# Will this change to a Trainium2 kernel pass its check?

The kernel runs 3 model parts in a row (swinl, vae, smol135) on the 8 cores of one Trainium2 chip. It is written with Tile and Bass and kept as a source tree under src/, which a build step joins into one file. The check builds it, runs it in the instruction-level simulator with the race detector on, and compares the outputs with a reference. The source before the change passes.

## The change

~~~diff
--- a/src/swinl/back.py
+++ b/src/swinl/back.py
@@ -7,7 +7,7 @@
     st.wait("sp", sent)
     plan.chunks(m, ("up", 2), ("down", 2), ("up", 3), ("down", 3))
     m.loads["c1"] = m.stream.send(vae_plan.conv(m, m.v.wc1, "c1"))
-    m.loads["rest"] = m.stream.send(plan.down_rest(m), depth=4)
+    m.loads["k"] = m.stream.send(vae_plan.attention(m, "k"))
     for g in range(2):
         oproj.heads(m, g, 0)
     pipes.warm(m, 4, 12)
@@ -20,7 +20,7 @@
     m.projected = later[1]
     h2t, high = ln2.first(m, there, late, i)
     pipes.warm(m, 7, 5)
-    low, tiles, gelus = mlp.run(m, h2t, high, later)
+    low = mlp.run(m, h2t, high, later)
     m.nc.scalar.preload_act_table_set("sqrt_and_others")
     m.stat, read = out.stats(m, low)
     m.x2 = out.save(m, read)
@@ -34,5 +34,5 @@
     m.sent1 = exchange.over(m)
     plan.landed(m, "dve", plan.SEL)
     consts.rope(m)
-    m.x2r = out.save_rest(m, mlp.rest(m, tiles))
+    m.up1 = mlp.later_up(m, 0, 8)
 
--- a/src/swinl/mlp.py
+++ b/src/swinl/mlp.py
@@ -33,7 +33,7 @@
     return m.st.act(m.nc.scalar.activation(out=hid[:, u, :], in_=ps, func=GELU, bias=column(m, "swinl_b_up", u)))
 def run(m, h2t, high, later):
     s, st = m.s, m.st
-    tiles = [m.bank[b][:, 100 * k : 100 * k + 100] for b, n in ((6, 4), (7, 2)) for k in range(n)]
+    tiles = [m.bank[6][:, 100 * k : 100 * k + 100] for k in range(4)]
     x1 = split(m, 0, s.x1, high, high)
     h2b = ln2.later(m, later)
     x1b = split(m, 1, s.x1b, h2b, h2b)
@@ -47,21 +47,21 @@
             m.h2tb = ln2.turn(m, h2b, x1b[1])
         if u >= 2:
             st.wait("pe", done[u - 2], *m.loads["down", (u - 2) // 6])
-            down(m, u - 2, tiles[:4], s.hid, 0)
+            down(m, u - 2, tiles, s.hid, 0)
             if u == 8:
                 st.wait("pe", *x1)
-                residual(m, tiles[:4], s.x1, 0)
+                residual(m, tiles, s.x1, 0)
     for u in (HIDDEN - 2, HIDDEN - 1):
         st.wait("pe", done[u])
-        i = down(m, u, tiles[:4], s.hid, 0)
-    return st.pe(i), tiles, done[-1]
-def rest(m, tiles):
-    s = m.s
+        i = down(m, u, tiles, s.hid, 0)
+    return st.pe(i)
+def rest(m, bank):
+    s, tiles = m.s, [m.bank[bank][:, 100 * k : 100 * k + 100] for k in range(2)]
     m.st.wait("pe", *m.loads["rest"])
     for u in range(HIDDEN):
-        i = down(m, u, tiles[4:], s.hid, 4)
+        i = down(m, u, tiles, s.hid, 4)
         if u == 1:
-            residual(m, tiles[4:], s.x1, 4)
+            residual(m, tiles, s.x1, 4)
     return m.st.pe(i)
 def later_up(m, a, b, *there):
     s, st = m.s, m.st
--- a/src/swinl/out.py
+++ b/src/swinl/out.py
@@ -11,9 +11,9 @@
 def save(m, there):
     m.st.wait("act", there)
     return m.st.act(m.nc.scalar.activation(out=m.v.xs[:, 0:100, :].rearrange("p t k -> p k t"), in_=m.bank[6][:, 0:400].rearrange("p (k t) -> p k t", k=4), func=COPY))
-def save_rest(m, there):
+def save_rest(m, bank, there):
     m.st.wait("act", there)
-    return m.st.act(m.nc.scalar.activation(out=m.s.xr[:].rearrange("p k t -> p (k t)"), in_=m.bank[7][:, 0:200], func=COPY))
+    return m.st.act(m.nc.scalar.activation(out=m.s.xr[:].rearrange("p k t -> p (k t)"), in_=m.bank[bank][:, 0:200], func=COPY))
 def rows(m, bank, out, tiles, *there, on="dve"):
     st, n = m.st, tiles[0].shape[1]
     ps = m.bank[bank][:n, 0:384].bitcast(BF16)
--- a/src/vae/attend.py
+++ b/src/vae/attend.py
@@ -5,15 +5,14 @@
 from src.swinl import out as layer1
 from src.swinl.config import HIDDEN
 from src.vae.config import ALL, N, TILES
-SCORES, ROWS, TURNED, SUMS, HERE = (1, 2), (0, 3, 4, 6), (7, 5), 1, (2, 3, 4, 6)
+SCORES, ROWS, TURNED, SUMS, HERE, VALUES, OUT = (1, 2), (0, 3, 4, 6), (7, 1), 2, (0, 3, 4, 6), (7, 1, 2, 0), (3, 4, 6, 7)
 def rows_of_h(m, n):
     v = m.v
     ps, e = pipes.flips(m, ROWS[n], [v.ht[:, r, k, :] for r in (2 * n, 2 * n + 1) for k in range(4)])
     return e, v.hn[:N, 2 * n : 2 * n + 2, :].rearrange("p r c -> p (r c)"), ps
 def run(m, q2, hidden):
     v, st, V, S, P = m.v, m.st, m.nc.vector, m.nc.scalar, m.nc.tensor
-    st.wait("act", mlp.later_down(m, hidden, 0, HIDDEN))
-    yb = st.act(S.activation(out=m.s.yb[:].rearrange("p f t -> p (f t)"), in_=m.bank[mlp.LATER[0]][:, 0:384], func=COPY))
+    mlp.later_down(m, hidden, 0, HIDDEN // 2)
     S.preload_act_table_set("exp_and_others")
     st.wait("pe", q2)
     scores, turned, best = [m.bank[b][:ALL, 0:384] for b in SCORES], [], []
@@ -25,8 +24,6 @@
                 i = P.matmul(ps[:, 96 * (r % 4) : 96 * (r % 4) + 96], lhsT=v.q2[:, k, :], rhs=v.ht[:, r, k, :], start=False, stop=k == TILES - 1, skip_group_check=True)
         e = st.pe(i)
         turned += [rows_of_h(m, n) for n in (2 * c, 2 * c + 1)]
-        if c == 0:
-            m.yob = layer1.rows(m, 5, m.s.yob, [m.s.yb[:, f, :] for f in range(6)], yb, on="act")
         st.wait("dve", e)
         best.append(softmax.neg_max(V, v.mx[:ALL, c : c + 1], ps))
     st.wait("dve", st.dve(best[1]))
@@ -37,8 +34,8 @@
         if n < 2:
             st.wait("dve", e)
             rows.append(st.dve(V.tensor_copy(out, ps)))
+    later = mlp.later_down(m, hidden, HIDDEN // 2, HIDDEN)
     st.wait("act", top)
-    st.wait("pe", m.yob)
     for c in range(2):
         e = st.act(softmax.exp(S, v.p[:ALL, 384 * c : 384 * c + 384], scores[c], v.mx[:ALL, 2:3]))
         st.wait("pe", e)
@@ -52,6 +49,8 @@
         e, out, ps = turned[n]
         st.wait("act", e)
         rows.append(st.act(S.activation(out=out, in_=ps, func=COPY)))
+    st.wait("act", later)
+    yb = st.act(S.activation(out=m.s.yb[:].rearrange("p f t -> p (f t)"), in_=m.bank[mlp.LATER[0]][:, 0:384], func=COPY))
     st.wait("pe", *rows)
     sums = m.bank[SUMS][:, 0:ALL]
     for t in range(8):
@@ -65,7 +64,7 @@
         st.wait("dve", st.pe(i), rec)
         ph = st.dve(V.tensor_tensor(out=v.ph[:, c, :], in0=here[c], in1=v.rec[:], op=ALU.mult))
     st.wait("pe", ph, *m.loads["v"])
-    spots = [m.bank[b][:, 0:ALL] for b in (7, 5, 0, 1)]
+    spots = [m.bank[b][:, 0:ALL] for b in VALUES]
     mix = [None, None]
     for o, e in enumerate(pipes.dense(m, spots, v.wv, v.ph)):
         b = column(m, "vae_b_v", o)
@@ -75,8 +74,10 @@
         else:
             mix[1] = st.act(S.activation(out=v.mix[:, o, :], in_=spots[o], func=IDENT, bias=b))
     st.wait("pe", *mix, *m.loads["o"])
-    for o, e in enumerate(pipes.dense(m, here, v.wo, v.mix)):
+    spots = [m.bank[b][:, 0:ALL] for b in OUT]
+    for o, e in enumerate(pipes.dense(m, spots, v.wo, v.mix)):
         st.wait("dve", e)
-        yt = st.dve(V.scalar_tensor_tensor(out=v.yt[:, o, :], in0=here[o], scalar=column(m, "vae_b_o", o), in1=v.xin[:, o, :], op0=ALU.add, op1=ALU.add))
+        yt = st.dve(V.scalar_tensor_tensor(out=v.yt[:, o, :], in0=spots[o], scalar=column(m, "vae_b_o", o), in1=v.xin[:, o, :], op0=ALU.add, op1=ALU.add))
+    m.yob = layer1.rows(m, mlp.LATER[0], m.s.yob, [m.s.yb[:, f, :] for f in range(6)], yb, on="act")
     return yt
 
--- a/src/vae/first.py
+++ b/src/vae/first.py
@@ -8,7 +8,7 @@
     m.biases = m.stream.send(plan.biases(m))
     st.wait("sp", m.sent1)
     m.loads["c2"] = m.stream.send(plan.conv(m, v.wc2, "c2"), depth=4)
-    m.loads["k"] = m.stream.send(plan.attention(m, "k"), depth=4)
+    m.loads["q"] = m.stream.send(plan.attention(m, "q"), depth=4)
     V.memset(v.s1[:, :, XS : XS + 1], 0.0)
     V.memset(v.s2[:, :, XS - 1 : XS], 0.0)
     spots = pipes.pairs(m, FIRST, XS - 1)
@@ -17,7 +17,7 @@
         P.matmul(spots[o], lhsT=v.ct[0:2, 128 * o : 128 * o + 128], rhs=m.c.ones[0:2, 0 : XS - 1], start=o % 2 == 0, stop=False, skip_group_check=True)
     scale = norms.group_scale(m, NORM, v.st1, (m.got["st1"], 16), "vae_g_r1", "vae_b_r1")
     S.preload_act_table_set("silu_and_others")
-    m.up1 = mlp.later_up(m, 0, 8)
+    m.up2 = mlp.later_up(m, 8, 16)
     there = gn.activate(m, v.s1, lambda k: v.xs[:, :, k], WIDE, 2, scale, (m.got["tail"], 2), m.x2)
     done = pipes.conv(m, spots, v.wc1, v.s1, [(e, w) for e, w in zip(there, m.loads["c1"])])
     S.preload_act_table_set("sqrt_and_others")
@@ -31,6 +31,6 @@
         send.finish()
     m.sent2 = exchange.over(m)
     m.folded = fold.run(m, (2, 3))
-    m.up2 = mlp.later_up(m, 8, 16)
+    m.up3 = mlp.later_up(m, 16, 24)
     return spots
 
--- a/src/vae/queries.py
+++ b/src/vae/queries.py
@@ -3,16 +3,18 @@
 from src.common.consts import column
 from src.smol135 import plan as decode_plan
 from src.swinl import mlp
+from src.vae import plan
 from src.vae.config import ALL, NORM, SCALE, TILES
 def run(m, h):
     v, st, V, P = m.v, m.st, m.nc.vector, m.nc.tensor
     st.wait("sp", m.conv2, *((m.got[f"h{r}"], 2) for r in range(8)))
+    m.loads["v"], m.loads["o"] = ([e] for e in m.stream.send(plan.attention(m, "v", "o")))
     m.stream.send(decode_plan.projections(m) + decode_plan.cache(m, "k", range(6)) + decode_plan.cache(m, "v", range(6)) + decode_plan.out(m) + decode_plan.mlp(m))
     V.memset(v.one[0:1, :], 1.0)
     bias = st.dve(V.tensor_copy(v.bk[:], column(m, "vae_b_k", n=4)))
     hidden = mlp.later_gelu(m, (m.up1, m.up2, m.up3))
     spots = [m.bank[o][:, 0:ALL] for o in range(TILES)]
-    st.wait("pe", *h, m.xin, *m.loads["q"])
+    st.wait("pe", *h, m.xin, m.yo, *m.loads["q"])
     for o, e in enumerate(pipes.dense(m, spots, v.wq, v.h, v.h8)):
         st.wait("dve", e)
         q = st.dve(V.tensor_scalar(out=v.qt[:, o, :], in0=spots[o], scalar1=column(m, "vae_b_q", o), scalar2=None, op0=ALU.add))
--- a/src/vae/second.py
+++ b/src/vae/second.py
@@ -1,12 +1,13 @@
 from src.common import exchange, norms, pipes
 from src.common.api import IDENT
 from src.swinl import mlp, out
-from src.vae import gn, plan
+from src.swinl import plan as layer1
+from src.vae import gn
 from src.vae.config import ALL, HALO, N, NORM, SECOND, TAIL, TILES, WIDE, XS
 def run(m, first):
     v, st, V, S, P = m.v, m.st, m.nc.vector, m.nc.scalar, m.nc.tensor
     st.wait("sp", m.sent2)
-    m.loads["q"], m.loads["v"], m.loads["o"] = ([e] for e in m.stream.send(plan.attention(m, "q", "v", "o"), depth=4))
+    m.loads["rest"] = m.stream.send(layer1.down_rest(m), depth=4)
     scale = norms.group_scale(m, NORM, v.st2, (m.got["st2"], 16), "vae_g_r2", "vae_b_r2")
     spots = pipes.pairs(m, SECOND, XS - 2)
     st.wait("pe", *m.biases[2:], m.folded)
@@ -33,6 +34,6 @@
         send.finish()
     m.sent3 = exchange.over(m)
     m.conv2 = done[-1]
-    m.yo = out.rows(m, 0, m.s.yo, out.tiles(m), m.x2, m.x2r)
-    m.up3 = mlp.later_up(m, 16, 24, m.x2r)
+    m.x2r = out.save_rest(m, 0, mlp.rest(m, 0))
+    m.yo = out.rows(m, 1, m.s.yo, out.tiles(m), m.x2, m.x2r)
 
~~~

## Review

The change moves several loads, PSUM banks and matmul groups between phases of the swinl and vae layers. Which files does src/ hold, and where are the functions that the change touches likely to lie?

~~~text
$ wc -l src/*
    1 src/NAME
  206 src/build.py
   15 src/common/api.py
   96 src/common/arena.py
   79 src/common/consts.py
   32 src/common/cores.py
   74 src/common/exchange.py
   33 src/common/norms.py
   41 src/common/order.py
   32 src/common/pipes.py
   16 src/common/softmax.py
   28 src/common/stream.py
   21 src/main.py
   65 src/schedule.py
   29 src/smol135/attn.py
    4 src/smol135/config.py
   15 src/smol135/keys.py
   34 src/smol135/mix.py
   44 src/smol135/mlp.py
   14 src/smol135/plan.py
   10 src/smol135/prep.py
   25 src/smol135/project.py
   24 src/smol135/rms.py
   22 src/smol135/rope.py
   41 src/smol135/scores.py
   85 src/swinl/attn.py
   37 src/swinl/back.py
   22 src/swinl/config.py
   56 src/swinl/front.py
   54 src/swinl/ln1.py
   58 src/swinl/ln2.py
   87 src/swinl/mlp.py
   24 src/swinl/oproj.py
   29 src/swinl/out.py
   34 src/swinl/plan.py
   45 src/swinl/qkv.py
   81 src/vae/attend.py
    5 src/vae/config.py
   35 src/vae/first.py
    9 src/vae/fold.py
   22 src/vae/gn.py
   23 src/vae/normed.py
   10 src/vae/plan.py
   29 src/vae/queries.py
   10 src/vae/rows.py
   37 src/vae/second.py
 1793 total
~~~

The listing shows 46 files, with src/schedule.py at 65 lines. In which order does src/schedule.py run the phases?

~~~text
$ cat -n src/schedule.py | sed -n '1,65p'
1	from contextlib import ExitStack
2	from concourse import mybir
3	from src.common import arena, consts, cores, exchange, order, stream
4	from src.common.api import BF16
5	from src.smol135 import attn as decode_attn
6	from src.smol135 import mlp as decode_mlp
7	from src.smol135 import prep as decode_prep
8	from src.swinl import back as swinl_back
9	from src.swinl import front as swinl_front
10	from src.vae import attend, first, normed, queries, second
11	from src.vae import rows as vae_rows
12	class Machine:
13	    pass
14	def run(tc, ins, outs):
15	    with ExitStack() as stack:
16	        m = Machine()
17	        m.tc, m.nc, m.ins, m.outs = tc, tc.nc, ins, outs
18	        arena.draw(m, stack)
19	        m.lanes = [order.lanes(m, n) for n in "abcd"]
20	        m.stream = stream.Stream(m)
21	        exchange.place(m)
22	        consts.place(m)
23	        nc = m.nc
24	        m.y0, m.y1 = nc.dram_tensor("y0_all", [1280, 768], BF16), nc.dram_tensor("y1_all", [768, 512], BF16)
25	        with tc.manual_schedule(engines={mybir.EngineType.Pool, mybir.EngineType.SP}):
26	            layers(m)
27	def section(m, n, name, stages):
28	    m.st, done = order.Steps(m, m.lanes[n]), {}
29	    m.used.clear()
30	    with m.tc.tile_critical(name=name, done=done):
31	        stages(m)
32	        for lane in order.Lanes._fields:
33	            if m.st.count[lane]:
34	                done[m.st.last(lane)] = order.whole(m.used.values())
35	        if n == 0:
36	            for event, views in m.stream.finished().items():
37	                done.setdefault(event, []).extend(views)
38	def layers(m):
39	    s, v, d = m.s, m.v, m.d
40	    section(m, 0, "layers", through_vae)
41	    exchange.collect(m, m.y0, [(lambda r: m.y0[96 * cores.BLOCKS[r] : 96 * cores.BLOCKS[r] + 96, :], s.yo[:96, :]), (lambda r: m.y0[768 + 64 * r : 832 + 64 * r, :], s.yob[:64, :])])
42	    store(m, 0, m.y0, [(slice(0, 96), s.yo[:96, :]), (slice(768, 832), s.yob[:64, :])], [slice(96, 768), slice(832, 1280)])
43	    section(m, 1, "decode_attn", decode_attn.run)
44	    exchange.gather(m, d.x1all, d.x1[:].rearrange("p f b -> p (f b)"), "R p f -> S p R f")
45	    exchange.collect(m, m.y1, [(lambda r: m.y1[96 * cores.BLOCKS[r] : 96 * cores.BLOCKS[r] + 96, :], v.yo[:96, :])])
46	    store(m, 1, m.y1, [(slice(0, 96), v.yo[:96, :])], [slice(96, 768)])
47	    section(m, 2, "decode_mlp", decode_mlp.share)
48	    exchange.reduce_to_first(m, d.parts, d.part)
49	    section(m, 3, "decode_total", decode_mlp.total)
50	    m.nc.sync.dma_start(out=m.outs[2][:, :], in_=d.yo[:16, 0:576])
51	def through_vae(m):
52	    swinl_back.run(m, swinl_front.run(m))
53	    second.run(m, first.run(m))
54	    h = normed.run(m)
55	    decode_prep.run(m)
56	    q2, hidden = queries.run(m, h)
57	    yt = attend.run(m, q2, hidden)
58	    vae_rows.run(m, 0, yt)
59	def store(m, n, there, own, others):
60	    for arm in m.tc.SwitchCoreId([mybir.EngineType.SP], n=exchange.ARMS):
61	        if arm.logical % 8 == 0:
62	            for rows, mine in own:
63	                m.nc.sync.dma_start(out=m.outs[n][rows, :], in_=mine)
64	            for rows in others:
65	                m.nc.sync.dma_start(out=m.outs[n][rows, :], in_=there[rows, :])
~~~

In through_vae the schedule is front, back, first, second, normed, prep, queries, attend, vae_rows. How do later_up, later_gelu, later_down and LATER in src/swinl/mlp.py use banks, and what do they wait for?

~~~text
$ cat -n src/swinl/mlp.py | sed -n '1,80p'
1	from src.common.api import ALU, GELU
2	from src.common.consts import column
3	from src.swinl import ln2, oproj, plan
4	from src.swinl.config import HIDDEN
5	RING = (4, 5, 0, 1)
6	LATER = (5, 6, 7)
7	def split(m, batch, x1, *there):
8	    s, st, V, out = m.s, m.st, m.nc.vector, []
9	    for (ps, cols), e in zip(oproj.spots(m, batch), there):
10	        n = ps.shape[0]
11	        st.wait("dve", e)
12	        st.wait("dve", st.dve(V.tensor_copy(x1[:n, 0, cols], ps)))
13	        out.append(st.dve(V.tensor_tensor(out=x1[:n, 1, cols], in0=ps, in1=x1[:n, 0, cols], op=ALU.subtract)))
14	    return out
15	def up(m, u, ps, src, start=True):
16	    for k in range(6):
17	        i = m.nc.tensor.matmul(ps, lhsT=m.s.wup[u // 6][:, k, 128 * (u % 6) : 128 * (u % 6) + 128], rhs=src[:, k, :], start=start and k == 0, stop=k == 5, skip_group_check=True)
18	    return i
19	def down(m, u, spots, hid, first):
20	    for k, out in enumerate(spots):
21	        f = first + k
22	        i = m.nc.tensor.matmul(out, lhsT=m.s.wdn[u // 6][:, u % 6, 128 * f : 128 * f + 128], rhs=hid[:, u, :], start=u == 0 and k == 0, stop=u == HIDDEN - 1, skip_group_check=True)
23	    return i
24	def residual(m, spots, x1, first):
25	    P, n = m.nc.tensor, spots[0].shape[1]
26	    plan.landed(m, "pe", plan.BD)
27	    for k, out in enumerate(spots):
28	        cols = slice(128 * (first + k), 128 * (first + k) + 128)
29	        for part in range(2):
30	            P.matmul(out, lhsT=x1[:n, part, cols], rhs=m.c.eye[:n, :n], start=False, stop=False, skip_group_check=True)
31	        P.matmul(out, lhsT=m.s.bd[0:1, cols], rhs=m.c.ones[0:1, 0:n], start=False, stop=False, skip_group_check=True)
32	def gelu(m, u, ps, hid):
33	    return m.st.act(m.nc.scalar.activation(out=hid[:, u, :], in_=ps, func=GELU, bias=column(m, "swinl_b_up", u)))
34	def run(m, h2t, high, later):
35	    s, st = m.s, m.st
36	    tiles = [m.bank[b][:, 100 * k : 100 * k + 100] for b, n in ((6, 4), (7, 2)) for k in range(n)]
37	    x1 = split(m, 0, s.x1, high, high)
38	    h2b = ln2.later(m, later)
39	    x1b = split(m, 1, s.x1b, h2b, h2b)
40	    done = []
41	    for u in range(HIDDEN):
42	        st.wait("pe", *(h2t if u == 0 else x1[u - 2 : u - 1] if u in (2, 3) else done[u - 4 : u - 3] if u >= 4 else ()), *m.loads["up", u // 6])
43	        ps = m.bank[RING[u % 4]][:, 0:100]
44	        st.wait("act", st.pe(up(m, u, ps, s.h2t)))
45	        done.append(gelu(m, u, ps, s.hid))
46	        if u == 18:
47	            m.h2tb = ln2.turn(m, h2b, x1b[1])
48	        if u >= 2:
49	            st.wait("pe", done[u - 2], *m.loads["down", (u - 2) // 6])
50	            down(m, u - 2, tiles[:4], s.hid, 0)
51	            if u == 8:
52	                st.wait("pe", *x1)
53	                residual(m, tiles[:4], s.x1, 0)
54	    for u in (HIDDEN - 2, HIDDEN - 1):
55	        st.wait("pe", done[u])
56	        i = down(m, u, tiles[:4], s.hid, 0)
57	    return st.pe(i), tiles, done[-1]
58	def rest(m, tiles):
59	    s = m.s
60	    m.st.wait("pe", *m.loads["rest"])
61	    for u in range(HIDDEN):
62	        i = down(m, u, tiles[4:], s.hid, 4)
63	        if u == 1:
64	            residual(m, tiles[4:], s.x1, 4)
65	    return m.st.pe(i)
66	def later_up(m, a, b, *there):
67	    s, st = m.s, m.st
68	    st.wait("pe", m.h2tb, m.x2, *there)
69	    for u in range(a, b):
70	        i = up(m, u, m.bank[LATER[u // 8]][:, 64 * (u % 8) : 64 * (u % 8) + 64], s.h2tb, start=u % 8 == 0)
71	    return st.pe(i)
72	def later_gelu(m, banks):
73	    m.nc.scalar.preload_act_table_set("gelu_apprx_tanh_and_others")
74	    out = []
75	    for u in range(HIDDEN):
76	        m.st.wait("act", banks[u // 8])
77	        out.append(gelu(m, u, m.bank[LATER[u // 8]][:, 64 * (u % 8) : 64 * (u % 8) + 64], m.s.hidb))
78	    return out
79	def later_down(m, hidden, a, b):
80	    s, st = m.s, m.st
~~~

later_up waits for m.h2tb and m.x2 and starts each LATER bank 5, 6, 7. The last lines of later_down are open. What banks and engines does src/swinl/mlp.py use in later_down?

~~~text
$ cat -n src/swinl/mlp.py | sed -n '79,87p'
79	def later_down(m, hidden, a, b):
80	    s, st = m.s, m.st
81	    spots = [m.bank[LATER[0]][:, 64 * f : 64 * f + 64] for f in range(6)]
82	    for u in range(a, b):
83	        st.wait("pe", hidden[max(u, 7)])
84	        i = down(m, u, spots, s.hidb, 0)
85	        if u == 0:
86	            residual(m, spots, s.x1b, 0)
87	    return st.pe(i)
~~~

later_down uses bank 5. The diff for src/vae/second.py puts mlp.rest into bank 0 and out.rows into bank 1. Which banks and reads of second.run lie before them?

~~~text
$ cat -n src/vae/second.py | sed -n '1,37p'
1	from src.common import exchange, norms, pipes
2	from src.common.api import IDENT
3	from src.swinl import mlp, out
4	from src.vae import gn, plan
5	from src.vae.config import ALL, HALO, N, NORM, SECOND, TAIL, TILES, WIDE, XS
6	def run(m, first):
7	    v, st, V, S, P = m.v, m.st, m.nc.vector, m.nc.scalar, m.nc.tensor
8	    st.wait("sp", m.sent2)
9	    m.loads["q"], m.loads["v"], m.loads["o"] = ([e] for e in m.stream.send(plan.attention(m, "q", "v", "o"), depth=4))
10	    scale = norms.group_scale(m, NORM, v.st2, (m.got["st2"], 16), "vae_g_r2", "vae_b_r2")
11	    spots = pipes.pairs(m, SECOND, XS - 2)
12	    st.wait("pe", *m.biases[2:], m.folded)
13	    for o in range(TILES):
14	        P.matmul(spots[o], lhsT=v.b2[0:1, 128 * o : 128 * o + 128], rhs=m.c.ones[0:1, 0 : XS - 2], start=o % 2 == 0, stop=False, skip_group_check=True)
15	        P.matmul(spots[o], lhsT=m.c.eye, rhs=v.xs[:, HALO:XS, o], start=False, stop=False, skip_group_check=True)
16	    S.preload_act_table_set("silu_and_others")
17	    there = gn.activate(m, v.s2, lambda k: first[k], WIDE - 2, 1, scale)
18	    done = pipes.conv(m, spots, v.wc2, v.s2, [(e, w) for e, w in zip(there, m.loads["c2"])])
19	    S.preload_act_table_set("sqrt_and_others")
20	    for k in range(TILES):
21	        st.wait("dve", done[k // 2])
22	        i = V.bn_stats(out=v.st3l[:, 6 * k : 6 * k + 6], in_=spots[k][:, 0:N])
23	        if k % 2:
24	            e = st.dve(i)
25	            st.wait("act", e)
26	            for j in (k - 1, k):
27	                S.activation(out=v.xin[:, j, 0:N], in_=spots[j][:, 0:N], func=IDENT)
28	                m.xin = st.act(S.activation(out=v.xin[:, j, N:ALL], in_=spots[j][:, WIDE : WIDE + TAIL], func=IDENT))
29	    e = gn.moments(m, v.st3l[:], N, v.m2[:], v.sum3[:], e)
30	    st.wait("pool", e)
31	    for send in exchange.sends(m):
32	        send.to_all(v.st3[:, send.r, :], v.sum3[:], m.got["st3"])
33	        send.finish()
34	    m.sent3 = exchange.over(m)
35	    m.conv2 = done[-1]
36	    m.yo = out.rows(m, 0, m.s.yo, out.tiles(m), m.x2, m.x2r)
37	    m.up3 = mlp.later_up(m, 16, 24, m.x2r)
~~~

The banks of the changed attend.run are now a tuple of names per purpose. What does src/vae/attend.py hold in full, and in which order do its engines touch each bank?

~~~text
$ cat -n src/vae/attend.py | sed -n '1,80p'
1	from src.common import pipes, softmax
2	from src.common.api import ALU, BF16, COPY, IDENT
3	from src.common.consts import column
4	from src.swinl import mlp
5	from src.swinl import out as layer1
6	from src.swinl.config import HIDDEN
7	from src.vae.config import ALL, N, TILES
8	SCORES, ROWS, TURNED, SUMS, HERE = (1, 2), (0, 3, 4, 6), (7, 5), 1, (2, 3, 4, 6)
9	def rows_of_h(m, n):
10	    v = m.v
11	    ps, e = pipes.flips(m, ROWS[n], [v.ht[:, r, k, :] for r in (2 * n, 2 * n + 1) for k in range(4)])
12	    return e, v.hn[:N, 2 * n : 2 * n + 2, :].rearrange("p r c -> p (r c)"), ps
13	def run(m, q2, hidden):
14	    v, st, V, S, P = m.v, m.st, m.nc.vector, m.nc.scalar, m.nc.tensor
15	    st.wait("act", mlp.later_down(m, hidden, 0, HIDDEN))
16	    yb = st.act(S.activation(out=m.s.yb[:].rearrange("p f t -> p (f t)"), in_=m.bank[mlp.LATER[0]][:, 0:384], func=COPY))
17	    S.preload_act_table_set("exp_and_others")
18	    st.wait("pe", q2)
19	    scores, turned, best = [m.bank[b][:ALL, 0:384] for b in SCORES], [], []
20	    for c, ps in enumerate(scores):
21	        P.matmul(ps, lhsT=v.row[0:1, :], rhs=v.one[0:1, :], start=True, stop=False, skip_group_check=True)
22	        for r in range(4 * c, 4 * c + 4):
23	            st.wait("pe", (m.got[f"h{r}"], 2))
24	            for k in range(TILES):
25	                i = P.matmul(ps[:, 96 * (r % 4) : 96 * (r % 4) + 96], lhsT=v.q2[:, k, :], rhs=v.ht[:, r, k, :], start=False, stop=k == TILES - 1, skip_group_check=True)
26	        e = st.pe(i)
27	        turned += [rows_of_h(m, n) for n in (2 * c, 2 * c + 1)]
28	        if c == 0:
29	            m.yob = layer1.rows(m, 5, m.s.yob, [m.s.yb[:, f, :] for f in range(6)], yb, on="act")
30	        st.wait("dve", e)
31	        best.append(softmax.neg_max(V, v.mx[:ALL, c : c + 1], ps))
32	    st.wait("dve", st.dve(best[1]))
33	    top = st.dve(V.tensor_tensor(out=v.mx[:ALL, 2:3], in0=v.mx[:ALL, 0:1], in1=v.mx[:ALL, 1:2], op=ALU.min))
34	    rows = []
35	    for n in (0, 1, 2, 3):
36	        e, out, ps = turned[n]
37	        if n < 2:
38	            st.wait("dve", e)
39	            rows.append(st.dve(V.tensor_copy(out, ps)))
40	    st.wait("act", top)
41	    st.wait("pe", m.yob)
42	    for c in range(2):
43	        e = st.act(softmax.exp(S, v.p[:ALL, 384 * c : 384 * c + 384], scores[c], v.mx[:ALL, 2:3]))
44	        st.wait("pe", e)
45	        ps = m.bank[TURNED[c]][:N, 0 : 2 * ALL].bitcast(BF16)
46	        for t in range(4):
47	            i = P.transpose(out=ps[:, ALL * t : ALL * t + ALL], in_=v.p[:ALL, N * (4 * c + t) : N * (4 * c + t) + N], identity=m.c.eye[:ALL, :ALL])
48	        st.wait("dve", st.pe(i))
49	        pt = st.dve(V.tensor_copy(v.pt[:N, 4 * c : 4 * c + 4, :].rearrange("p t q -> p (t q)"), ps))
50	        rows.append(pt)
51	    for n in (2, 3):
52	        e, out, ps = turned[n]
53	        st.wait("act", e)
54	        rows.append(st.act(S.activation(out=out, in_=ps, func=COPY)))
55	    st.wait("pe", *rows)
56	    sums = m.bank[SUMS][:, 0:ALL]
57	    for t in range(8):
58	        i = P.matmul(sums, lhsT=m.c.ones[:N, :], rhs=v.pt[:N, t, :], start=t == 0, stop=t == 7)
59	    st.wait("dve", st.pe(i))
60	    rec = st.dve(V.reciprocal(v.rec[:], sums))
61	    here = [m.bank[b][:, 0:ALL] for b in HERE]
62	    for c in range(TILES):
63	        for t in range(8):
64	            i = P.matmul(here[c], lhsT=v.hn[:N, t, 128 * c : 128 * c + 128], rhs=v.pt[:N, t, :], start=t == 0, stop=t == 7)
65	        st.wait("dve", st.pe(i), rec)
66	        ph = st.dve(V.tensor_tensor(out=v.ph[:, c, :], in0=here[c], in1=v.rec[:], op=ALU.mult))
67	    st.wait("pe", ph, *m.loads["v"])
68	    spots = [m.bank[b][:, 0:ALL] for b in (7, 5, 0, 1)]
69	    mix = [None, None]
70	    for o, e in enumerate(pipes.dense(m, spots, v.wv, v.ph)):
71	        b = column(m, "vae_b_v", o)
72	        st.wait(("dve", "act")[o % 2], e)
73	        if o % 2 == 0:
74	            mix[0] = st.dve(V.tensor_scalar(out=v.mix[:, o, :], in0=spots[o], scalar1=b, scalar2=None, op0=ALU.add))
75	        else:
76	            mix[1] = st.act(S.activation(out=v.mix[:, o, :], in_=spots[o], func=IDENT, bias=b))
77	    st.wait("pe", *mix, *m.loads["o"])
78	    for o, e in enumerate(pipes.dense(m, here, v.wo, v.mix)):
79	        st.wait("dve", e)
80	        yt = st.dve(V.scalar_tensor_tensor(out=v.yt[:, o, :], in0=here[o], scalar=column(m, "vae_b_o", o), in1=v.xin[:, o, :], op0=ALU.add, op1=ALU.add))
~~~

The diff adds m.yo to a PE wait in src/vae/queries.py. Which banks does queries.run use, and who waits for what there?

~~~text
$ cat -n src/vae/queries.py | sed -n '1,29p'
1	from src.common import pipes
2	from src.common.api import ALU
3	from src.common.consts import column
4	from src.smol135 import plan as decode_plan
5	from src.swinl import mlp
6	from src.vae.config import ALL, NORM, SCALE, TILES
7	def run(m, h):
8	    v, st, V, P = m.v, m.st, m.nc.vector, m.nc.tensor
9	    st.wait("sp", m.conv2, *((m.got[f"h{r}"], 2) for r in range(8)))
10	    m.stream.send(decode_plan.projections(m) + decode_plan.cache(m, "k", range(6)) + decode_plan.cache(m, "v", range(6)) + decode_plan.out(m) + decode_plan.mlp(m))
11	    V.memset(v.one[0:1, :], 1.0)
12	    bias = st.dve(V.tensor_copy(v.bk[:], column(m, "vae_b_k", n=4)))
13	    hidden = mlp.later_gelu(m, (m.up1, m.up2, m.up3))
14	    spots = [m.bank[o][:, 0:ALL] for o in range(TILES)]
15	    st.wait("pe", *h, m.xin, *m.loads["q"])
16	    for o, e in enumerate(pipes.dense(m, spots, v.wq, v.h, v.h8)):
17	        st.wait("dve", e)
18	        q = st.dve(V.tensor_scalar(out=v.qt[:, o, :], in0=spots[o], scalar1=column(m, "vae_b_q", o), scalar2=None, op0=ALU.add))
19	    st.wait("pe", q, bias)
20	    there = pipes.dense(m, spots, v.wkt, v.qt)
21	    row = m.bank[NORM][0:1, 0:ALL]
22	    for e in range(TILES):
23	        i = P.matmul(row, lhsT=v.bk[:, e : e + 1], rhs=v.qt[:, e, :], start=e == 0, stop=e == TILES - 1)
24	    there.append(st.pe(i))
25	    for o, e in enumerate(there):
26	        st.wait("dve", e)
27	        out, ps = (v.q2[:, o, :], spots[o]) if o < TILES else (v.row[0:1, :], row)
28	        q2 = st.dve(V.tensor_scalar(out=out, in0=ps, scalar1=SCALE, scalar2=None, op0=ALU.mult))
29	    return q2, hidden
~~~

Helpers pairs, dense, flips, conv and warm are used throughout the changed phases. What banks, starts and waits do they contain in src/common/pipes.py?

~~~text
$ cat -n src/common/pipes.py | sed -n '1,32p'
1	from src.common.api import BF16
2	def dense(m, spots, w, *sources):
3	    st, out = m.st, []
4	    for o in range(4):
5	        at = 0
6	        for src in sources:
7	            n = src.shape[2]
8	            for k in range(4):
9	                i = m.nc.tensor.matmul(spots[o][:, at : at + n], lhsT=w[:, k, 128 * o : 128 * o + 128], rhs=src[:, k, :], start=k == 0, stop=k == 3)
10	            at += n
11	        out.append(st.pe(i))
12	    return out
13	def pairs(m, banks, n):
14	    return [m.bank[banks[o // 2]][:, 256 * (o % 2) : 256 * (o % 2) + n] for o in range(4)]
15	def conv(m, spots, w, src, there):
16	    st, P, n, out = m.st, m.nc.tensor, spots[0].shape[1], []
17	    for k in range(4):
18	        st.wait("pe", *there[k])
19	        for o in range(4):
20	            for j in range(3):
21	                i = P.matmul(spots[o], lhsT=w[:, k, j, 128 * o : 128 * o + 128], rhs=src[:, k, j : j + n], start=False, stop=k == 3 and j == 2, skip_group_check=True)
22	            if k == 3 and o % 2:
23	                out.append(st.pe(i))
24	    return out
25	def flips(m, bank, blocks):
26	    ps = m.bank[bank][: blocks[0].shape[1]].bitcast(BF16)
27	    for n, block in enumerate(blocks):
28	        i = m.nc.tensor.transpose(out=ps[:, 128 * n : 128 * n + 128], in_=block, identity=m.c.eye)
29	    return ps[:, 0 : 128 * len(blocks)], m.st.pe(i)
30	def warm(m, bank, n, start=True):
31	    for _ in range(n):
32	        m.nc.tensor.matmul(m.bank[bank][:, 256:512], lhsT=m.c.eye, rhs=m.c.tab16[:], start=start, stop=True, skip_group_check=True)
~~~

The diff changes the bank of save_rest and the place of rows. Which banks and tiles do rows, tiles, stats and save of src/swinl/out.py use, and with which waits?

~~~text
$ cat -n src/swinl/out.py | sed -n '1,29p'
1	from src.common.api import BF16, COPY
2	from src.common.cores import BLOCK, HALO
3	from src.vae import gn
4	def stats(m, there):
5	    s, st, V = m.s, m.st, m.nc.vector
6	    st.wait("dve", there)
7	    for k in range(4):
8	        i = V.bn_stats(out=s.st1[:, 6 * k : 6 * k + 6], in_=m.bank[6][:, 100 * k + HALO : 100 * k + HALO + BLOCK])
9	    read = st.dve(i)
10	    return gn.moments(m, s.st1[:], BLOCK, s.m2[:], s.sum[:], read), read
11	def save(m, there):
12	    m.st.wait("act", there)
13	    return m.st.act(m.nc.scalar.activation(out=m.v.xs[:, 0:100, :].rearrange("p t k -> p k t"), in_=m.bank[6][:, 0:400].rearrange("p (k t) -> p k t", k=4), func=COPY))
14	def save_rest(m, there):
15	    m.st.wait("act", there)
16	    return m.st.act(m.nc.scalar.activation(out=m.s.xr[:].rearrange("p k t -> p (k t)"), in_=m.bank[7][:, 0:200], func=COPY))
17	def rows(m, bank, out, tiles, *there, on="dve"):
18	    st, n = m.st, tiles[0].shape[1]
19	    ps = m.bank[bank][:n, 0:384].bitcast(BF16)
20	    st.wait("pe", *there)
21	    for f, tile in enumerate(tiles):
22	        i = m.nc.tensor.transpose(out=ps[:, 128 * f : 128 * f + 128], in_=tile, identity=m.c.eye)
23	    st.wait(on, st.pe(i))
24	    if on == "act":
25	        return st.act(m.nc.scalar.activation(out=out[:n, :], in_=ps, func=COPY))
26	    return st.dve(m.nc.vector.tensor_copy(out[:n, :], ps))
27	def tiles(m):
28	    own = slice(HALO, HALO + BLOCK)
29	    return [m.v.xs[:, own, f] for f in range(4)] + [m.s.xr[:, f, own] for f in range(2)]
~~~

Bank 6 holds up values 8 to 15, while the new first half of later_down waits on PE only to hidden[11] before rows_of_h(3) writes bank 6. That PE and ACT might be ordered by an event between queries and attend is the open point for bank 6. Which engines raise the h events in src/vae/normed.py, and which banks does it write?

~~~text
$ cat -n src/vae/normed.py | sed -n '1,23p'
1	from src.common import exchange, norms
2	from src.common.api import ALU, IDENT
3	from src.vae.config import ALL, N, NORM, TILES
4	def run(m):
5	    v, st, V, S = m.v, m.st, m.nc.vector, m.nc.scalar
6	    scale = norms.group_scale(m, NORM, v.st3, (m.got["st3"], 16), "vae_g_at", "vae_b_at")
7	    st.wait("dve", scale, m.xin)
8	    st.wait("act", scale, m.xin)
9	    out = []
10	    for h, a, b in ((v.h, 0, N), (v.h8, N, ALL)):
11	        for k in range(TILES):
12	            sc, sh = v.sc[:, k : k + 1], v.sh[:, k : k + 1]
13	            if k < 2:
14	                i = V.tensor_scalar(out=h[:, k, :], in0=v.xin[:, k, a:b], scalar1=sc, scalar2=sh, op0=ALU.mult, op1=ALU.add)
15	            else:
16	                j = S.activation(out=h[:, k, :], in_=v.xin[:, k, a:b], func=IDENT, scale=sc, bias=sh)
17	        out += [st.dve(i), st.act(j)]
18	    st.wait("pool", *out[:2])
19	    for send in exchange.sends(m):
20	        send.to_all(v.ht[:, send.r, :, :].rearrange("p k t -> p (k t)"), v.h[:].rearrange("p k t -> p (k t)"), m.got[f"h{send.r}"])
21	        send.finish()
22	    m.sent4 = exchange.over(m)
23	    return out
~~~

Bank 7 now holds up values 16 to 23 from the end of first.run. Does decode_prep in src/smol135/prep.py write a bank, or make PE wait for an event of ACT?

~~~text
$ cat -n src/smol135/prep.py | sed -n '1,10p'
1	def run(m):
2	    d, st, G = m.d, m.st, m.nc.gpsimd
3	    st.wait("pool", m.up3, m.conv2)
4	    fills = [(d.sc[:, 11, :], -1e30)] + [(t[:], 0.0) for t in (d.vnew, d.kr, d.qr, d.raw, d.swap, d.x, d.x1, d.part, d.parts)]
5	    fills += [(t[64:128, 4, :], 0.0) for t in (d.w3, d.wg, d.wu)]
6	    for view, value in fills:
7	        if view.shape[0] < 128:
8	            st.wait("pool", st.pool(i))
9	        i = G.memset(view, value)
10	    return st.pool(i)
~~~

normed raises its steps before later_gelu, and prep makes PE wait for nothing, so neither orders hidden[12] to hidden[15] with PE. Between the up values and rows_of_h(3) stands the maximum over the scores. Which engine and which waits does src/common/softmax.py hold, and could they order PE behind the last gelu reads?

~~~text
$ grep -rnE . src/common/softmax.py
1:from src.common.api import ALU, EXP, X
2:def neg_max(V, out, scores):
3:    return V.tensor_reduce(out=out, in_=scores, axis=X, op=ALU.max, negate=True)
4:def exp(S, out, scores, neg):
5:    return S.activation(out=out, in_=scores, func=EXP, bias=neg)
6:def spread_max(m, mx, n, banks, col, diag, there):
7:    st, V, P, eye = m.st, m.nc.vector, m.nc.tensor, m.c.eye32
8:    st.wait("pe", there)
9:    turned, out = m.bank[banks[0]][0:n, 0:128], m.bank[banks[1]][:, 0:n]
10:    e = st.pe(P.transpose(out=turned, in_=mx, identity=eye))
11:    st.wait("dve", e)
12:    e = st.dve(V.tensor_reduce(out=col[:n, :], in_=turned, axis=X, op=ALU.max))
13:    st.wait("dve", e)
14:    e = st.dve(V.tensor_scalar(out=diag[:n, :], in0=eye[:n, 0:n], scalar1=col[:n, :], scalar2=None, op0=ALU.mult))
15:    st.wait("pe", e)
16:    return out, st.pe(P.matmul(out, lhsT=m.c.ones32[:n, :], rhs=diag[:n, :], start=True, stop=True))
~~~

src/common/softmax.py puts neg_max on DVE with no wait, so it does not order PE behind ACT. PE knows hidden[11] when rows_of_h(3) writes bank 6, which gelu 12 to 15 read. Open: the banks in oproj.spots, fold.run and gn.activate, which were not read. Does the check report a race on bank 6?

## Verdict

1. The change moves the rest product to bank 0 in second.run, the up groups earlier, k, q, v and o to other places in the stream, and splits later_down at HIDDEN // 2 = 12.
2. Bank 0 and bank 1: rest stands behind the second conv on PE; rows waits for m.x2r, and queries now waits for m.yo before it writes banks 0 to 3. The readers inside gn.activate were not opened, so this is likely closed.
3. Weightiest: bank 6 (LATER[1]) holds up values 8 to 15, read by gelu on ACT. Before, later_down(0, 24) made PE wait through hidden[23] (mlp.py line 83) ahead of the scores. Now PE waits for hidden[7] to hidden[11]. Then rows_of_h(3) transposes into ROWS[3] = 6 ahead of the second later_down.
4. The waits between are q2, a DVE step, and got h0 to h7, raised by sends in normed ahead of later_gelu. In queries PE waits for h, m.xin, m.yo, the q load, q and bias; neg_max is on DVE. None of these lines carries hidden[12] to hidden[15]. Those reads cover columns 256 to 511 of bank 6; the eight transposes write 1024 bf16 values, all 512 float columns. ACT's reads and PE's writes are unordered: a data race.

Forecast: data race.

## The check

~~~text
tile_stack_swinl_vae_smol135.py: 44 modules, 1636 lines
E   concourse.bass_interp.WorkerRaceCondition: Worker process crashed during simulation: 1 (exit code 1), 2 (exit code 1), 3 (exit code 1), 4 (exit code 1), 5 (exit code 1)
E   Worker 1 raised bass_rust.PsumBankConflict: PSUM bank conflict (core 0): PE WRITE(bank6) and the earlier Activation READ(bank6) both use PSUM bank 6, partitions 0-31, and nothing orders them: the earlier instruction is Activation instruction #122 and engine PE is only synchronized with Activation instructions through #118. Two engines may not access one 2048-byte PSUM bank within the same 32-partition quadrant at the same time, reads included and whether or not their bytes overlap (here partitions 0-127 on Activation and 0-95 on PE): the bank is one single-ported RAM per partition and the hardware does not arbitrate. On trn2 the NEFF runs to completion and NRT reports TRAINIUM_NC_ERROR_TYPE_PSUM_COLLISION (NRT_EXEC_COMPLETED_WITH_ERR, code 1004), a colliding read can return corrupted data and a colliding Activation or DVE write is mostly dropped; measured for every pairing of a PE write, an Activation read or write and a DVE read or write in one block, clean across quadrants and across banks. Order the two with a semaphore wait, or put them on different banks. (neuron-cc's schedu
E   Prior Instruction I-6830 : ACT Activation out=[dt.bfloat16@timed_kernel/s_hidb_191_set+960:[[1536, 128], [1, 64]]] in=[dt.float32@bank6_set+448:[[512, 128], [1, 64]], dt.float32@timed_kernel/c_vec1_102_set+27:[[88, 128], [1, 1]], 1, 0] func=ActivationFunctionType.Gelu_apprx_tanh  update:S[a_act]++1 layer=timed_kernel
E   Current Instruction I-7080 :  PE Matmult out=[dt.bfloat16@bank6_set:[[1024, 96], [1, 128]]] in=[dt.bfloat16@timed_kernel/c_tab16_95_set:[[256, 128], [1, 128]], dt.bfloat16@timed_kernel/v_ht_148_set+2304:[[3072, 128], [1, 96]]] start_tensor_calc=True stop_tensor_calc=True is_transpose=True tile_size=(128, 128) tile_position=(0, 0)  layer=timed_kernel
E   Prior READ AP: PhysicalAccessPattern(ap=[[512, 128], [1, 64]], offset=448, dtype=dt.float32, dynamic_ap_info=None, memref='bank6', memsetref='bank6_set', shape_register=None, bass_ap=None)
E   Current WRITE AP: PhysicalAccessPattern(ap=[[1024, 96], [1, 128]], offset=0, dtype=dt.bfloat16, dynamic_ap_info=None, memref='bank6', memsetref='bank6_set', shape_register=None, bass_ap=None)
E   Prior Instruction Traceback:
E     File "test_sim_stack_swinl_vae_smol135.py", line 1161, in test_tile_stack_swinl_vae_smol135
E       _rtest()
E     File "test_sim_stack_swinl_vae_smol135.py", line 867, in test_tile_stack_swinl_vae_smol135
E       _ret = tile_stack_swinl_vae_smol135_kernel(tc, ins, outs)
E     File "src/main.py:21, in tile_stack_swinl_vae_smol135_kernel
E       schedule__run(tc, ins, outs)
E     File "src/schedule.py:26, in schedule__run
E       schedule__layers(m)
E     File "src/schedule.py:40, in schedule__layers
E       schedule__section(m, 0, "layers", schedule__through_vae)
E     File "src/schedule.py:31, in schedule__section
E       stages(m)
E     File "src/schedule.py:56, in schedule__through_vae
E       q2, hidden = vae_queries__run(m, h)
E     File "src/vae/queries.py:15, in vae_queries__run
E       hidden = swinl_mlp__later_gelu(m, (m.up1, m.up2, m.up3))
E     File "src/swinl/mlp.py:77, in swinl_mlp__later_gelu
E       out.append(swinl_mlp__gelu(m, u, m.bank[swinl_mlp__LATER[u // 8]][:, 64 * (u % 8) : 64 * (u % 8) + 64], m.s.hidb))
E     File "src/swinl/mlp.py:33, in swinl_mlp__gelu
E       return m.st.act(m.nc.scalar.activation(out=hid[:, u, :], in_=ps, func=common_api__GELU, bias=common_consts__column(m, "swinl_b_up", u)))
E   Current Instruction Traceback:
E     File "test_sim_stack_swinl_vae_smol135.py", line 1161, in test_tile_stack_swinl_vae_smol135
E       _rtest()
E     File "test_sim_stack_swinl_vae_smol135.py", line 867, in test_tile_stack_swinl_vae_smol135
E       _ret = tile_stack_swinl_vae_smol135_kernel(tc, ins, outs)
E     File "src/main.py:21, in tile_stack_swinl_vae_smol135_kernel
E       schedule__run(tc, ins, outs)
E     File "src/schedule.py:26, in schedule__run
E       schedule__layers(m)
E     File "src/schedule.py:40, in schedule__layers
E       schedule__section(m, 0, "layers", schedule__through_vae)
E     File "src/schedule.py:31, in schedule__section
E       stages(m)
...
E       ps, e = common_pipes__flips(m, vae_attend__ROWS[n], [v.ht[:, r, k, :] for r in (2 * n, 2 * n + 1) for k in range(4)])
E     File "src/common/pipes.py:28, in common_pipes__flips
E       i = m.nc.tensor.transpose(out=ps[:, 128 * n : 128 * n + 128], in_=block, identity=m.c.eye)
E   (The other workers' errors are in this exception's `raised`, and on stderr.)
1 failed
~~~

## Finding the cause

The check raised PsumBankConflict: PE write to bank 6 against the ACT read of the value at float column 448, which is gelu 15, with PE ordered four ACT steps short of it. The question for this patch is whether a PE wait for hidden[15] ahead of rows_of_h(3) orders bank 6 and leaves the rest of the kernel passing.

The message names PE WRITE(bank6) in pipes.flips, called for rows_of_h(3), after the ACT read of gelu 15 (offset 448 = 64 * 7). later_gelu reads up values 8 to 15 from LATER[1] = 6. The change cut the later_down ahead of the scores to HIDDEN // 2 = 12, so line 83 of src/swinl/mlp.py makes PE wait up to hidden[11] alone; the second half, which waits through hidden[23], now stands behind the transposes. PE is ordered with ACT instruction 118, and 122 - 118 = 4 = 15 - 11, so gelu 12 to 15 are unordered. Before the change PE waited for hidden[23] first. The patch makes PE wait for hidden[15] ahead of the pair of transposes with c == 1, and the split of later_down stays.

~~~diff
--- a/src/vae/attend.py
+++ b/src/vae/attend.py
@@ -23,6 +23,8 @@
             for k in range(TILES):
                 i = P.matmul(ps[:, 96 * (r % 4) : 96 * (r % 4) + 96], lhsT=v.q2[:, k, :], rhs=v.ht[:, r, k, :], start=False, stop=k == TILES - 1, skip_group_check=True)
         e = st.pe(i)
+        if c == 1:
+            st.wait("pe", hidden[15])
         turned += [rows_of_h(m, n) for n in (2 * c, 2 * c + 1)]
         st.wait("dve", e)
         best.append(softmax.neg_max(V, v.mx[:ALL, c : c + 1], ps))
~~~

The conflict on bank 6 disappears, since the ACT step of gelu 15 comes behind all earlier ones on that engine. Bank 7 is covered by the hidden[23] wait in the second later_down ahead of TURNED[0]. The kernel likely passes; the banks used in fold.run and gn.activate were not read.

~~~text
tile_stack_swinl_vae_smol135.py: 44 modules, 1638 lines
Relative error of output 0 in the simulator: 3.999e-03
Relative error of output 1 in the simulator: 4.591e-03
Relative error of output 2 in the simulator: 5.544e-03
1 passed
~~~

## Why

In src/vae/attend.py the change cut the later_down ahead of the scores to its first 12 units, so its PE waits, set in src/swinl/mlp.py, ended at hidden[11]. Bank 6, the second entry of LATER, holds up values 8 to 15, which gelu reads on ACT. rows_of_h(3) then transposed into bank 6. The check raised PsumBankConflict: PE WRITE against ACT READ of instruction 122, with PE synchronized through 118. With the single added PE wait for hidden[15] ahead of the transposes of c == 1, and the split kept, the kernel passed.

In these runs, the overwrite of bank 6 failed where PE had waited for gelu no further than hidden[11], and held where PE had first waited for hidden[15] or, as in the source before the change, for hidden[23].

Read before the verdict: src/schedule.py:1-65, src/swinl/mlp.py:1-80, src/swinl/mlp.py:79-87, src/vae/second.py:1-37, src/vae/attend.py:1-80, src/vae/queries.py:1-29, src/common/pipes.py:1-32, src/swinl/out.py:1-29, src/vae/normed.py:1-23, src/smol135/prep.py:1-10.
